# Will this change to a Trainium2 kernel pass its check?

The kernel runs 3 model parts in a row (mamba780, stable3, mt5d) on the 8 cores of one Trainium2 chip. It is written with Tile and Bass and kept as a source tree under src/, which a build step joins into one file. The check builds it, runs it in the instruction-level simulator with the race detector on, and compares the outputs with a reference. The source before the change passes.

## The change

~~~diff
--- a/src/main.py
+++ b/src/main.py
@@ -23,9 +23,5 @@
         for loads in (mamba_plan.small_loads, stable_plan.small_loads):
             for name, pieces in loads(k):
                 k.stream.start(name, pieces, "scalar")
-        consts.make(k)
-        consts.make_late(k)
-        schedule.mamba(k)
-        schedule.stable(k)
-        schedule.mt5(k)
+        schedule.run(k)
 
--- a/src/mamba780/inproj.py
+++ b/src/mamba780/inproj.py
@@ -1,23 +1,28 @@
 from src.common import pe
 from src.common.base import F32, FN, P
-from src.mamba780.config import CC, HEADS, KC, PIECE, T, UC
+from src.mamba780.config import CC, HEADS, KC, PIECE, PIECES, T, UC
 def steps(k):
     ps = k.bank(6, (P, HEADS), F32, "m_ps_dt")
     pe.chain(k, ps[:], [(k["m_ht"][:, c, :], k["m_wdt"][:, c, :]) for c in range(KC)])
     return ps
-def project(k, ps, name, chunks):
-    for c in range(KC):
-        for m in range(chunks):
-            opens = c == 0 and m % 4 == 0
-            weight = k[f"{name}{c // PIECE}"][:, c % PIECE, m * P : (m + 1) * P]
-            k.nc.tensor.matmul(ps[:, m, :], weight, k["m_ht"][:, c, :], start=opens, stop=c == KC - 1, skip_group_check=True)
+class Projection:
+    def __init__(self, k, name, bank, chunks):
+        self.k, self.name, self.chunks = k, name, chunks
+        self.ps = k.bank(bank, (P, chunks, T), F32, "ps_" + name)
+    def add(self, n):
+        k, weight = self.k, self.k[f"{self.name}{n}"]
+        for c in range(PIECE):
+            for m in range(self.chunks):
+                opens = n == 0 and c == 0 and m % 4 == 0
+                closes = n == PIECES - 1 and c == PIECE - 1
+                k.nc.tensor.matmul(self.ps[:, m, :], weight[:, c, m * P : (m + 1) * P], k["m_ht"][:, n * PIECE + c, :], start=opens, stop=closes, skip_group_check=True)
 def channels(k):
-    ps = k.bank(0, (P, UC, T), F32, "m_ps_u")
-    project(k, ps, "m_wu", UC)
-    k.nc.scalar.copy(k["m_ut"][:, :2, 3 : 3 + T], ps[:, :2, :])
-    k.nc.vector.tensor_copy(k["m_ut"][:, 2:, 3 : 3 + T], ps[:, 2:, :])
+    return Projection(k, "m_wu", 0, UC)
 def gate(k):
-    ps = k.bank(2, (P, CC, T), F32, "m_ps_z")
-    project(k, ps, "m_wz", CC)
-    k.nc.scalar.activation(out=k["m_gate"][:], in_=ps[:], func=FN.Silu)
+    return Projection(k, "m_wz", 2, CC)
+def keep_channels(k, u):
+    k.nc.scalar.copy(k["m_ut"][:, 4:, 3 : 3 + T], u.ps[:, 4:, :])
+    k.nc.vector.tensor_copy(k["m_ut"][:, :4, 3 : 3 + T], u.ps[:, :4, :])
+def keep_gate(k, z):
+    k.nc.scalar.activation(out=k["m_gate"][:], in_=z.ps[:], func=FN.Silu)
 
--- a/src/mamba780/norm.py
+++ b/src/mamba780/norm.py
@@ -1,25 +1,28 @@
 from src.common import pe
-from src.common.base import ALU, BF16, F32, FN, P, spread
+from src.common.base import ALU, BF16, F32, P, spread
 from src.common.norms import rms_scale
-from src.mamba780.config import CC, CH, D, EPS, HEADS, KC, T, TAPS, UC
-def vectors(k):
-    nc = k.nc
+from src.mamba780.config import CC, EPS, HEADS, KC, T, TAPS, UC
+def spread_vectors(k):
     ps = k.bank(3, (P, 3 * HEADS), F32, "m_ps_vec")
     pe.chain(k, ps[:], [(k["ones"][:1, :], k["m_small"][:])])
-    nc.vector.tensor_copy(k["m_vec"][:], ps[:])
+    k.nc.vector.tensor_copy(k["m_vec"][:], ps[:])
+def diagonals(k):
+    nc = k.nc
+    nc.gpsimd.memset(k["m_ut"][:, :, :3], 0.0)
     for half in range(2):
         rows = slice(64 * half, 64 * half + 64)
-        nc.vector.tensor_copy(k["m_scol"][rows, :], k["m_vec"][rows, 2 * HEADS + half :: 2])
-    col = k.bank(7, (P, 2, 512), BF16, "m_ps_col")
+        nc.gpsimd.tensor_copy(k["m_scol"][rows, :], k["m_vec"][rows, 2 * HEADS + half :: 2])
+    col = k.bank(7, (P, UC, TAPS), BF16, "m_ps_tap")
     for m in range(UC):
-        pe.flip(k, col[:, 0, TAPS * m : TAPS * m + TAPS], k["m_taps"][:, m * P : (m + 1) * P])
-    pe.flip(k, col[:, 1, :CC], k["m_go"][:])
-    nc.vector.tensor_copy(k["m_tcol"][:], col[:, 0, : UC * TAPS].rearrange("p (m j) -> p m j", j=TAPS))
-    nc.vector.tensor_copy(k["m_gcol"][:], col[:, 1, :CC])
+        pe.flip(k, col[:, m, :], k["m_taps"][:, m * P : (m + 1) * P])
+    nc.vector.tensor_copy(k["m_tcol"][:], col[:])
     for m in range(UC):
         nc.gpsimd.tensor_tensor(out=k["m_diag"][:, m], in0=spread(k["ident"][:], 1, TAPS), in1=spread(k["m_tcol"][:, m], 2, P), op=ALU.mult)
     nc.gpsimd.tensor_tensor(out=k["m_sdiag"][:], in0=spread(k["ident"][:], 1, CC), in1=spread(k["m_scol"][:], 2, P), op=ALU.mult)
-    nc.gpsimd.memset(k["m_ut"][:, :, :3], 0.0)
+def gain_columns(k):
+    col = k.bank(7, (P, CC), BF16, "m_ps_go")
+    pe.flip(k, col[:], k["m_go"][:])
+    k.nc.vector.tensor_copy(k["m_gcol"][:], col[:])
 def norm(k):
     nc = k.nc
     rms_scale(k, k["m_scale"][:], k["m_x"][:], k["m_junk"][:], EPS)
--- a/src/mamba780/outproj.py
+++ b/src/mamba780/outproj.py
@@ -33,7 +33,7 @@
         nc.vector.bn_stats(out=stat[:, 6 * n : 6 * n + 6], in_=out[:, a:b])
 def hand_over(k, every):
     exchange.gather(k, every[:].bitcast(F32), k["m_out"][FIRST:].bitcast(F32))
-    pe.warm(k, 4, k["m_mg"][:].rearrange("p c t -> p (c t)"), WARM)
+    pe.warm(k, 4, k["m_out"][:, :OUT], 2 * WARM)
 def store(k, every):
     first, out = k["m_first"], k.outs[0].rearrange("p (r n) -> p r n", r=8)
     k.nc.gpsimd.dma_start(out=out[FIRST:], in_=every[:, :, :OUT])
--- a/src/mamba780/plan.py
+++ b/src/mamba780/plan.py
@@ -6,21 +6,21 @@
     ("m_xs", (P, OUT), BF16, "boot", "mamba_out"),
     ("m_small", (1, 3 * HEADS), BF16, "boot", "mamba_in"),
     ("m_ga", (P, KC), BF16, "boot", "mamba_norm"),
-    ("m_go", (CC, P), BF16, "boot", "mamba_in"),
-    ("m_taps", (TAPS, UC * P), BF16, "boot", "mamba_in"),
+    ("m_go", (CC, P), BF16, "boot", "mamba_mix"),
+    ("m_taps", (TAPS, UC * P), BF16, "boot", "mamba_decay"),
     ("m_wdt", (P, KC, HEADS), BF16, "boot", "mamba_in"),
-    *((f"m_wu{n}", (P, PIECE, UC * P), BF16, "boot", "mamba_in") for n in range(PIECES)),
-    *((f"m_wz{n}", (P, PIECE, CH), BF16, "boot", "mamba_in") for n in range(PIECES)),
+    *((f"m_wu{n}", (P, PIECE, UC * P), BF16, "boot", "mamba_decay") for n in range(PIECES)),
+    *((f"m_wz{n}", (P, PIECE, CH), BF16, "boot", "mamba_mix") for n in range(PIECES)),
     ("m_wo", (P, CC, D), BF16, "boot", "mamba_out"),
     ("m_junk", (P, D), BF16, "mamba_norm", "mamba_norm"),
     ("m_xn", (P, D), BF16, "mamba_norm", "mamba_norm"),
     ("m_scale", (P, 1), F32, "mamba_norm", "mamba_norm"),
-    ("m_ht", (P, KC, T), BF16, "mamba_norm", "mamba_in"),
+    ("m_ht", (P, KC, T), BF16, "mamba_norm", "mamba_mix"),
     ("m_vec", (P, 3 * HEADS), F32, "mamba_norm", "mamba_decay"),
     ("m_gcol", (P, CC), F32, "mamba_norm", "mamba_mix"),
-    ("m_tcol", (P, UC, TAPS), BF16, "mamba_norm", "mamba_in"),
+    ("m_tcol", (P, UC, TAPS), BF16, "mamba_norm", "mamba_decay"),
     ("m_diag", (P, UC, TAPS, P), BF16, "mamba_norm", "mamba_conv"),
-    ("m_scol", (P, CC), F32, "mamba_norm", "mamba_in"),
+    ("m_scol", (P, CC), F32, "mamba_norm", "mamba_decay"),
     ("m_sdiag", (P, CC, P), BF16, "mamba_norm", "mamba_mix"),
     ("m_ut", (P, UC, T + 4), BF16, "boot", "mamba_conv"),
     ("m_gate", (P, CC, T), F32, "mamba_in", "mamba_mix"),
@@ -52,10 +52,11 @@
     yield "m_ga", one(i["mamba780_g_a"][:].rearrange("(p c) -> p c", p=P))
     yield "m_wdt", one(i["mamba780_w_dt"][:, :].rearrange("(p c) n -> p c n", p=P))
     yield "m_wz0", one(wz[:, parts[0], :])
+    taps = i["mamba780_taps"]
     for n, part in enumerate(parts):
         yield f"m_wu{n}", [(at[:, :, :CH], wu[:, part, ds(pid * CH, CH)]), (at[:, :, CH:], wu[:, part, 8 * CH :])]
-    taps = i["mamba780_taps"]
-    yield "m_taps", [(at[:, :CH], taps[:, ds(pid * CH, CH)]), (at[:, CH:], taps[:, 8 * CH :])]
+        if n == 0:
+            yield "m_taps", [(at[:, :CH], taps[:, ds(pid * CH, CH)]), (at[:, CH:], taps[:, 8 * CH :])]
     for n, part in enumerate(parts[1:]):
         yield f"m_wz{n + 1}", one(wz[:, part, :])
     yield "m_go", one(i["mamba780_g_o"][:].rearrange("(c p) -> c p", p=P))
--- a/src/schedule.py
+++ b/src/schedule.py
@@ -1,5 +1,5 @@
-from src.common import pe
-from src.common.base import F32, P
+from src.common import consts, pe
+from src.common.base import ENGINE, F32, P
 from src.mamba780 import conv, decay, inproj
 from src.mamba780 import mix as mamba_mix
 from src.mamba780 import norm as mamba_norm
@@ -15,23 +15,32 @@
     "mt5_self", "mt5_cross", "mt5_ffn", "end",
 ]
 def mamba(k):
-    pe.warm(k, 7, k["ones"][:], 36)
+    pe.warm(k, 7, k["ones"][:], 20)
     swap = mamba_out.open_exchange(k)
     k.enter("mamba_norm")
     mamba_norm.norm(k)
     k.enter("mamba_in")
-    dt = inproj.steps(k)
-    mamba_norm.vectors(k)
+    mamba_norm.spread_vectors(k)
+    steps = inproj.steps(k)
+    u, z = inproj.channels(k), inproj.gate(k)
+    z.add(0)
     k.enter("mamba_decay")
-    decay.step_sizes(k, dt)
+    decay.step_sizes(k, steps)
+    u.add(0)
+    mamba_norm.diagonals(k)
     decay.fades(k)
-    inproj.channels(k)
-    inproj.gate(k)
+    u.add(1)
+    u.add(2)
+    inproj.keep_channels(k, u)
     k.enter("mamba_conv")
+    z.add(1)
     conv.conv(k)
     k.enter("mamba_mix")
     mamba_mix.links(k)
     mamba_mix.values(k)
+    z.add(2)
+    inproj.keep_gate(k, z)
+    mamba_norm.gain_columns(k)
     mamba_mix.mix(k)
     k.enter("mamba_out")
     mamba_out.shares(k, swap)
@@ -47,17 +56,28 @@
     k.enter("stable_pairs")
     qkv.query(k)
     values.clear_pad(k)
+    k.enter("stable_t0")
+    first = [scores.products(k, 0, a) for a in range(2)]
+    scores.sums(k, 0, 0, first[0])
+    qkv.key_and_value(k)
+    scores.sums(k, 0, 1, first[1])
+    scores.softmax(k, 0)
     mix = k.bank(7, (P, HEADS * B), F32, "s_ps_mix")
-    for t in range(TILES):
-        k.enter(f"stable_t{t}")
+    for t in range(1, TILES + 1):
+        if t < TILES:
+            k.enter(f"stable_t{t}")
+            first = [scores.products(k, t, 0)]
+        values.weights(k, t - 1)
+        if t < TILES:
+            first.append(scores.products(k, t, 1))
+            for a in range(2):
+                scores.sums(k, t, a, first[a])
+        values.turn(k, t - 1)
+        if t < TILES:
+            scores.softmax(k, t)
+        values.mix(k, t - 1, mix)
         if t == 1:
             mamba_out.store(k, k["s_y0"])
-        s = scores.scores(k, t)
-        if t == 0:
-            qkv.key_and_value(k)
-        scores.softmax(k, t, s)
-        values.weights(k, t)
-        values.mix(k, t, mix)
     values.finish(k, mix)
     k.enter("stable_out")
     stable_out.send(k)
@@ -73,4 +93,11 @@
     cross.run(k)
     k.enter("mt5_ffn")
     ffn.run(k)
+def run(k):
+    with k.tc.manual_schedule(engines={ENGINE.PE, ENGINE.Activation, ENGINE.DVE, ENGINE.Pool}):
+        consts.make(k)
+        consts.make_late(k)
+        mamba(k)
+        stable(k)
+        mt5(k)
 
--- a/src/stable3/norm.py
+++ b/src/stable3/norm.py
@@ -42,7 +42,7 @@
             else:
                 nc.vector.tensor_scalar(out=out, in0=in_, scalar1=gain, scalar2=bias, op0=ALU.mult, op1=ALU.add)
 def plain_row(k):
-    nc, x = k.nc, k["s_x2"]
-    nc.gpsimd.tensor_copy(x[:, :WIDE].rearrange("p (r n) -> p r n", n=OUT), k["s_y0"][:, :, :OUT])
-    nc.gpsimd.tensor_copy(x[:, WIDE:], x[:, : D - WIDE])
+    act, x = k.nc.scalar, k["s_x2"]
+    act.copy(x[:, :WIDE].rearrange("p (r n) -> p r n", n=OUT), k["s_y0"][:, :, :OUT])
+    act.copy(x[:, WIDE:], x[:, : D - WIDE])
 
--- a/src/stable3/plan.py
+++ b/src/stable3/plan.py
@@ -7,9 +7,9 @@
     ("s_g", (2 * KC, P), BF16, "boot", "stable_norm"),
     ("s_turn", (1, 2 * TURN), BF16, "boot", "stable_norm"),
     ("s_wq", (P, KC, CH), BF16, "boot", "stable_pairs"),
-    ("s_wk", (P, KC, CH), BF16, "mamba_hand", "stable_t0"),
+    ("s_wk", (P, KC, CH), BF16, "stable_norm", "stable_t0"),
     ("s_wv", (P, KC, CH), BF16, "stable_norm", "stable_t0"),
-    *((f"s_k{t}{a}", (P, HALF, E), BF16, "stable_norm", f"stable_t{t}") for t in range(TILES) for a in range(2)),
+    *((f"s_k{t}{a}", (P, HALF, E), BF16, ("boot", "mamba_hand")[a] if t == 0 else "stable_norm", f"stable_t{t}") for t in range(TILES) for a in range(2)),
     *((f"s_v{t}{a}", (P, FILLED), BF16, "stable_norm" if t < 2 else "stable_t1", f"stable_t{t}") for t in range(TILES) for a in range(2)),
     ("s_wo", (E, 32, CH), BF16, "stable_t1", "stable_out"),
     ("s_gb", (P, 2, KC), F32, "mamba_norm", "stable_norm"),
@@ -37,13 +37,15 @@
 ]
 def loads(k):
     i = k.ins
-    for n in "qkv":
-        yield f"s_w{n}", [(at[:], i[f"stable3_w_{n}"][:, :].rearrange("(c p) n -> p c n", p=P))]
     past = i["stable3_k_past"].rearrange("b h s e -> (b h) s e").rearrange("(t p) s e -> t p s e", p=P)
     keys = [(f"s_k{t}{a}", [(at[:], past[t, :, a * HALF : (a + 1) * HALF, :])]) for t in range(TILES) for a in range(2)]
+    new = [(f"s_w{n}", [(at[:], i[f"stable3_w_{n}"][:, :].rearrange("(c p) n -> p c n", p=P))]) for n in "qkv"]
     past = i["stable3_v_past"].rearrange("b h (p i) e -> (b h p) (i e)", i=GROUP).rearrange("(o p) n -> p o n", p=P)
     values = [(f"s_v{n // 2}{n % 2}", [(at[:], past[:, n * BLOCK : (n + 1) * BLOCK, :])]) for n in range(2 * TILES)]
-    yield from keys[:4]
+    yield new[0]
+    yield from keys[:2]
+    yield from new[1:]
+    yield from keys[2:4]
     yield from values[:2]
     yield from keys[4:]
     yield from values[2:]
--- a/src/stable3/qkv.py
+++ b/src/stable3/qkv.py
@@ -2,7 +2,7 @@
 from src.common.base import ALU, AX, F32, P, spread
 from src.stable3.config import B, CH, E, HEADS, KC, TILES, TURN
 def project(k, n):
-    ps = k.bank(n + 1, (B, CH), F32, "s_ps_qkv")
+    ps = k.bank((1, 6, 7)[n], (B, CH), F32, "s_ps_qkv")
     pe.chain(k, ps[:], [(k["s_ht"][:, c, :], k["s_w" + "qkv"[n]][:, c, :]) for c in range(KC)])
     k.nc.scalar.copy(k["s_qkv"][:, n, :], ps[:])
 def pairs(k, first, count):
--- a/src/stable3/scores.py
+++ b/src/stable3/scores.py
@@ -1,24 +1,22 @@
 from src.common import pe
 from src.common.base import ALU, AX, F32, FN, P, spread
 from src.stable3.config import E, HALF, RUN, SCALE
-def scores(k, t):
-    nc = k.nc
-    q = spread(k["s_q"][:, t, :], 1, HALF)
-    for a in range(2):
-        prod = k[f"s_prod{a}"]
-        nc.vector.tensor_tensor(out=prod[:], in0=k[f"s_k{t}{a}"][:], in1=q, op=ALU.mult)
-        ps = k.bank(2 * a, (P, 2, 512), F32, "s_ps_s")
-        part = HALF // 2
-        for g in range(2):
-            rows = prod[:, g * part : (g + 1) * part]
-            out = ps[:, g, : part * RUN].rearrange("p (s e) -> p s e", e=RUN)
-            pe.chain(k, out, [(k["ident"][:], rows[:, :, e : e + RUN]) for e in range(0, E, RUN)])
-        sums = k["s_s"][:, t, a * HALF : (a + 1) * HALF].rearrange("p (g s) -> p g s", g=2)
-        nc.vector.tensor_reduce(out=sums, in_=ps[:, :, : part * RUN].rearrange("p g (s e) -> p g s e", e=RUN), axis=AX.X, op=ALU.add)
-    return k["s_s"][:, t, :]
-def softmax(k, t, s):
+def products(k, t, a):
+    prod, part = k[f"s_prod{a}"], HALF // 2
+    k.nc.vector.tensor_tensor(out=prod[:], in0=k[f"s_k{t}{a}"][:], in1=spread(k["s_q"][:, t, :], 1, HALF), op=ALU.mult)
+    ps = k.bank(2 * a, (P, 2, 512), F32, "s_ps_s")
+    for g in range(2):
+        rows = prod[:, g * part : (g + 1) * part]
+        out = ps[:, g, : part * RUN].rearrange("p (s e) -> p s e", e=RUN)
+        pe.chain(k, out, [(k["ident"][:], rows[:, :, e : e + RUN]) for e in range(0, E, RUN)])
+    return ps
+def sums(k, t, a, ps):
+    part = HALF // 2
+    out = k["s_s"][:, t, a * HALF : (a + 1) * HALF].rearrange("p (g s) -> p g s", g=2)
+    k.nc.vector.tensor_reduce(out=out, in_=ps[:, :, : part * RUN].rearrange("p g (s e) -> p g s e", e=RUN), axis=AX.X, op=ALU.add)
+def softmax(k, t):
     nc, soft = k.nc, k["s_soft"][:, t]
-    new = k["s_new"][:, t : t + 1]
+    s, new = k["s_s"][:, t, :], k["s_new"][:, t : t + 1]
     top, shift, total, fresh = (soft[:, n : n + 1] for n in range(4))
     nc.vector.tensor_reduce(out=top, in_=s, axis=AX.X, op=ALU.max)
     nc.vector.tensor_scalar(out=shift, in0=top, scalar1=new, scalar2=-SCALE, op0=ALU.max, op1=ALU.mult)
--- a/src/stable3/values.py
+++ b/src/stable3/values.py
@@ -3,18 +3,17 @@
 from src.stable3.config import BLOCK, E, FILLED, GROUP, HEADS, S
 def weights(k, t):
     nc, soft = k.nc, k["s_soft"][:, t]
-    inverse = soft[:, 4:5]
-    pm = k[f"s_pm{t % 2}"]
-    p = k["s_p"][:, t, :].rearrange("m (p i) -> m i p", i=GROUP)
+    inverse, p = soft[:, 4:5], k["s_p"][:, t, :]
+    nc.vector.tensor_scalar(out=p, in0=p, scalar1=inverse, scalar2=None, op0=ALU.mult)
+    out = k[f"s_pm{t % 2}"][:].rearrange("m i (g p) -> m i g p", g=GROUP)
     mask = spread(spread(k["octet"][:], 1, GROUP), 3, S // GROUP)
-    out = pm[:].rearrange("m i (g p) -> m i g p", g=GROUP)
-    nc.vector.tensor_scalar(out=k["s_p"][:, t, :], in0=k["s_p"][:, t, :], scalar1=inverse, scalar2=None, op0=ALU.mult)
-    nc.vector.tensor_tensor(out=out, in0=spread(p, 2, GROUP), in1=mask, op=ALU.mult)
+    nc.vector.tensor_tensor(out=out, in0=spread(p.rearrange("m (p i) -> m i p", i=GROUP), 2, GROUP), in1=mask, op=ALU.mult)
+    nc.vector.tensor_scalar(out=k["s_vs"][:, t, :E], in0=k["s_vn"][:, t, :], scalar1=soft[:, 3:4], scalar2=inverse, op0=ALU.mult, op1=ALU.mult)
+def turn(k, t):
     ps = k.bank(4 + t % 2, (P, GROUP, P), BF16, "s_ps_pt")
     for i in range(GROUP):
-        pe.flip(k, ps[:, i, :], pm[:, i, :])
-    nc.scalar.copy(k[f"s_pt{t % 2}"][:], ps[:])
-    nc.vector.tensor_scalar(out=k["s_vs"][:, t, :E], in0=k["s_vn"][:, t, :], scalar1=soft[:, 3:4], scalar2=inverse, op0=ALU.mult, op1=ALU.mult)
+        pe.flip(k, ps[:, i, :], k[f"s_pm{t % 2}"][:, i, :])
+    k.nc.scalar.copy(k[f"s_pt{t % 2}"][:], ps[:])
 def mix(k, t, ps):
     pe.chain(k, ps[:, t * P : (t + 1) * P], [(k["s_vs"][:, t, :], k["ident"][:])], first=t == 0, last=False)
     pt = k[f"s_pt{t % 2}"]
~~~

## Review

The diff moves many tile lifetimes in the two plan files and puts four engines under manual_schedule. The first question, from the lifetime tuples of the diff, is where src/ places tiles by phase, and where k.bank, k.enter, manual_schedule and the stream's start are defined.

~~~text
$ grep -rnE 'def (bank|enter|start|place|flip|chain|warm|gather|__getitem__)|manual_schedule|class |arena|PHASES' src
src/main.py:4:from src.common.arena import Arena
src/main.py:18:        arena = Arena(tc, schedule.STAGES, rows)
src/main.py:19:        arena.open(stack)
src/main.py:20:        k = Kernel(tc, ins, outs, arena)
src/common/base.py:12:class _At:
src/common/base.py:13:    def __getitem__(self, index):
src/common/arena.py:11:class Arena:
src/common/arena.py:39:        self.sbuf = stack.enter_context(self.tc.sbuf_pool(name="arena", bufs=1))
src/common/arena.py:41:    def __getitem__(self, name):
src/common/arena.py:46:    def bank(self, first, shape, dtype, name):
src/common/stream.py:5:class Stream:
src/common/stream.py:12:    def start(self, name, pieces, queue="sync"):
src/common/stream.py:23:        order, rows = self.k.arena.order, self.k.arena.rows
src/common/exchange.py:4:class Exchange:
src/common/exchange.py:15:def gather(k, every, mine):
src/common/pe.py:2:def chain(k, out, pairs, first=True, last=True):
src/common/pe.py:6:def warm(k, bank, view, n):
src/common/pe.py:10:def flip(k, out, in_):
src/common/kernel.py:1:class Kernel:
src/common/kernel.py:2:    def __init__(self, tc, ins, outs, arena):
src/common/kernel.py:3:        self.tc, self.nc, self.ins, self.outs, self.arena = tc, tc.nc, ins, outs, arena
src/common/kernel.py:5:    def enter(self, stage):
src/common/kernel.py:7:    def __getitem__(self, name):
src/common/kernel.py:8:        return self.arena[name]
src/common/kernel.py:9:    def bank(self, *args):
src/common/kernel.py:10:        return self.arena.bank(*args)
src/common/kernel.py:12:        return self.arena["eps"][:rows, {1e-5: 0, 1e-6: 1}[value]].unsqueeze(1)
src/build.py:3:The modules import each other as usual, by full path: "from src.common.arena import place", "from src.common import arena".
src/build.py:43:class Module:
src/build.py:112:            self.edit(n.lineno, line.index(n.name.encode(), line.index(b"class " if isinstance(n, ast.ClassDef) else b"def ", n.col_offset) + 4), n.name, self.prefix + n.name)
src/build.py:181:    def place(name):
~~~

The grep showed Arena at src/common/arena.py:11, its bank at line 46, Stream.start at src/common/stream.py:12 and Kernel.enter at src/common/kernel.py:5; no line of src/ before the change names manual_schedule. How does Arena turn a lifetime into bytes, and what does it do when a tile is fetched outside its lifetime or when a bank is opened twice?

~~~text
$ cat -n src/common/arena.py | sed -n '1,70p'
1	from src.common.base import P, WORD
2	SBUF_BYTES = 212_800
3	ALIGN = 64
4	BANK = 2048
5	BANKS = 8
6	def width(shape, dtype):
7	    n = WORD[dtype]
8	    for s in shape[1:]:
9	        n *= s
10	    return n
11	class Arena:
12	    def __init__(self, tc, stages, rows):
13	        self.tc, self.order = tc, {s: i for i, s in enumerate(stages)}
14	        self.rows = {r[0]: r for r in rows}
15	        assert len(self.rows) == len(rows), "a tile name is used twice"
16	        self.offset = self._place(rows)
17	        self.tiles, self.counts = {}, {}
18	    def _life(self, row):
19	        a, b = self.order[row[3]], self.order[row[4]]
20	        assert a <= b, row
21	        return a, b
22	    def _place(self, rows):
23	        offset, placed = {}, []
24	        for row in sorted(rows, key=lambda r: (-width(r[1], r[2]), self._life(r)[0])):
25	            size = -(-width(row[1], row[2]) // ALIGN) * ALIGN
26	            a, b = self._life(row)
27	            taken = sorted((o, o + s) for o, s, c, d in placed if a <= d and c <= b)
28	            at = 0
29	            for lo, hi in taken:
30	                if at + size <= lo:
31	                    break
32	                at = max(at, hi)
33	            assert at + size <= SBUF_BYTES, f"no room for {row[0]}: {at + size} bytes"
34	            offset[row[0]] = at
35	            placed.append((at, size, a, b))
36	        self.used = max(o + s for o, s, _, _ in placed)
37	        return offset
38	    def open(self, stack):
39	        self.sbuf = stack.enter_context(self.tc.sbuf_pool(name="arena", bufs=1))
40	        self.psum = stack.enter_context(self.tc.psum_pool(name="banks", bufs=1))
41	    def __getitem__(self, name):
42	        if name not in self.tiles:
43	            _, shape, dtype, _, _ = self.rows[name]
44	            self.tiles[name] = self.sbuf.tile(list(shape), dtype, name=name, offset=self.offset[name])
45	        return self.tiles[name]
46	    def bank(self, first, shape, dtype, name):
47	        n = self.counts[name] = self.counts.get(name, 0) + 1
48	        assert first * BANK + width(shape, dtype) <= BANKS * BANK and shape[0] <= P
49	        return self.psum.tile(list(shape), dtype, name=f"{name}_{n}", offset=first * BANK)
~~~

Arena fixes offsets at lines 22-37 from declared stages and creates a tile at its first fetch (lines 41-45); lines 46-49 make a fresh PSUM tile per bank call, with no stage check. Two hazards follow: a tile used outside its stages, and a bank reused while still read. Next, from k.stream.start in the diff: when are load tiles created and on which queues?

~~~text
$ cat -n src/common/stream.py | sed -n '1,60p'
1	from src.common.order import follow
2	PIECE = 1280
3	RING = 14
4	LOADED = 16
5	class Stream:
6	    def __init__(self, k, lists):
7	        self.k, self.waiting = k, [load for loads in lists for load in loads]
8	        self.ring = [k.tc.alloc_semaphore(f"load_{n}") for n in range(RING)]
9	        self.turn, self.held = 0, None
10	    def hold(self, arrived):
11	        self.held = arrived
12	    def start(self, name, pieces, queue="sync"):
13	        k, sem = self.k, self.ring[self.turn % RING]
14	        self.turn += 1
15	        tile = k[name]
16	        piece = PIECE if name.startswith("s_") else None
17	        with k.tc.tile_critical(name=f"load_{name}", done={(sem, LOADED * len(pieces)): [tile[:]]}) as section:
18	            for index, source in pieces:
19	                getattr(k.nc, queue).dma_start(out=tile[index], in_=source, max_dma_last_dim=piece).then_inc(sem, LOADED)
20	        if self.held is not None:
21	            follow(k, section, self.held.ins, "bulk load after a gather")
22	    def reach(self, stage):
23	        order, rows = self.k.arena.order, self.k.arena.rows
24	        now = [load for load in self.waiting if order[rows[load[0]][3]] <= order[stage]]
25	        self.waiting = [load for load in self.waiting if order[rows[load[0]][3]] > order[stage]]
26	        for load in now:
27	            self.start(*load)
~~~

Stream.start fetches the tile when the stage is reached (lines 15, 22-27) and shares RING = 14 semaphores among successive loads (lines 3, 13), so the reordered load lists shift which loads share a semaphore: a third hazard, for semaphores. The diff's new schedule.run calls mamba and stable, whose bodies the diff reorders. In what order do the stages and PSUM banks of the old src/schedule.py stand?

~~~text
$ cat -n src/schedule.py | sed -n '1,76p'
1	from src.common import pe
2	from src.common.base import F32, P
3	from src.mamba780 import conv, decay, inproj
4	from src.mamba780 import mix as mamba_mix
5	from src.mamba780 import norm as mamba_norm
6	from src.mamba780 import outproj as mamba_out
7	from src.mt5d import cross, ffn, memory, selfattn
8	from src.stable3 import norm as stable_norm
9	from src.stable3 import outproj as stable_out
10	from src.stable3 import qkv, scores, values
11	from src.stable3.config import B, HEADS, TILES
12	STAGES = [
13	    "boot", "mamba_norm", "mamba_in", "mamba_decay", "mamba_conv", "mamba_mix", "mamba_out", "mamba_hand",
14	    "stable_norm", "stable_qkv", "stable_pairs", "stable_t0", "stable_t1", "stable_t2", "stable_out",
15	    "mt5_self", "mt5_cross", "mt5_ffn", "end",
16	]
17	def mamba(k):
18	    pe.warm(k, 7, k["ones"][:], 36)
19	    swap = mamba_out.open_exchange(k)
20	    k.enter("mamba_norm")
21	    mamba_norm.norm(k)
22	    k.enter("mamba_in")
23	    dt = inproj.steps(k)
24	    mamba_norm.vectors(k)
25	    k.enter("mamba_decay")
26	    decay.step_sizes(k, dt)
27	    decay.fades(k)
28	    inproj.channels(k)
29	    inproj.gate(k)
30	    k.enter("mamba_conv")
31	    conv.conv(k)
32	    k.enter("mamba_mix")
33	    mamba_mix.links(k)
34	    mamba_mix.values(k)
35	    mamba_mix.mix(k)
36	    k.enter("mamba_out")
37	    mamba_out.shares(k, swap)
38	    mamba_out.project(k)
39	    k.enter("mamba_hand")
40	    mamba_out.hand_over(k, k["s_y0"])
41	def stable(k):
42	    stable_norm.vectors(k)
43	    stable_norm.norm(k)
44	    k.enter("stable_norm")
45	    stable_norm.plain_row(k)
46	    k.enter("stable_qkv")
47	    k.enter("stable_pairs")
48	    qkv.query(k)
49	    values.clear_pad(k)
50	    mix = k.bank(7, (P, HEADS * B), F32, "s_ps_mix")
51	    for t in range(TILES):
52	        k.enter(f"stable_t{t}")
53	        if t == 1:
54	            mamba_out.store(k, k["s_y0"])
55	        s = scores.scores(k, t)
56	        if t == 0:
57	            qkv.key_and_value(k)
58	        scores.softmax(k, t, s)
59	        values.weights(k, t)
60	        values.mix(k, t, mix)
61	    values.finish(k, mix)
62	    k.enter("stable_out")
63	    stable_out.send(k)
64	    memory.transpose(k)
65	    stable_out.project(k)
66	    stable_out.hand_over(k)
67	    memory.keys(k)
68	    stable_out.store(k)
69	def mt5(k):
70	    k.enter("mt5_self")
71	    selfattn.run(k, memory.values)
72	    k.enter("mt5_cross")
73	    cross.run(k)
74	    k.enter("mt5_ffn")
75	    ffn.run(k)
~~~

Most of the lifetimes that the diff edits lie in src/mamba780/plan.py. Which stages do the tiles around the hunk declare, among them those that the diff does not print?

~~~text
$ cat -n src/mamba780/plan.py | sed -n '1,66p'
1	from src.common.base import BF16, F32, P, at, ds
2	from src.mamba780.config import CC, CH, D, HEADS, KC, OUT, PACK, PIECE, PIECES, SLOT, T, TAPS, UC
3	from src.stable3.config import FIRST
4	ROWS = [
5	    ("m_x", (P, D), BF16, "boot", "mamba_norm"),
6	    ("m_xs", (P, OUT), BF16, "boot", "mamba_out"),
7	    ("m_small", (1, 3 * HEADS), BF16, "boot", "mamba_in"),
8	    ("m_ga", (P, KC), BF16, "boot", "mamba_norm"),
9	    ("m_go", (CC, P), BF16, "boot", "mamba_in"),
10	    ("m_taps", (TAPS, UC * P), BF16, "boot", "mamba_in"),
11	    ("m_wdt", (P, KC, HEADS), BF16, "boot", "mamba_in"),
12	    *((f"m_wu{n}", (P, PIECE, UC * P), BF16, "boot", "mamba_in") for n in range(PIECES)),
13	    *((f"m_wz{n}", (P, PIECE, CH), BF16, "boot", "mamba_in") for n in range(PIECES)),
14	    ("m_wo", (P, CC, D), BF16, "boot", "mamba_out"),
15	    ("m_junk", (P, D), BF16, "mamba_norm", "mamba_norm"),
16	    ("m_xn", (P, D), BF16, "mamba_norm", "mamba_norm"),
17	    ("m_scale", (P, 1), F32, "mamba_norm", "mamba_norm"),
18	    ("m_ht", (P, KC, T), BF16, "mamba_norm", "mamba_in"),
19	    ("m_vec", (P, 3 * HEADS), F32, "mamba_norm", "mamba_decay"),
20	    ("m_gcol", (P, CC), F32, "mamba_norm", "mamba_mix"),
21	    ("m_tcol", (P, UC, TAPS), BF16, "mamba_norm", "mamba_in"),
22	    ("m_diag", (P, UC, TAPS, P), BF16, "mamba_norm", "mamba_conv"),
23	    ("m_scol", (P, CC), F32, "mamba_norm", "mamba_in"),
24	    ("m_sdiag", (P, CC, P), BF16, "mamba_norm", "mamba_mix"),
25	    ("m_ut", (P, UC, T + 4), BF16, "boot", "mamba_conv"),
26	    ("m_gate", (P, CC, T), F32, "mamba_in", "mamba_mix"),
27	    ("m_step", (P, 4, HEADS), F32, "mamba_decay", "mamba_mix"),
28	    ("m_dta", (P, HEADS), F32, "mamba_decay", "mamba_decay"),
29	    ("m_nrun", (P, HEADS), F32, "mamba_decay", "mamba_decay"),
30	    ("m_fade", (P, HEADS, T), BF16, "mamba_decay", "mamba_mix"),
31	    ("m_us", (P, UC, T), BF16, "mamba_conv", "mamba_mix"),
32	    ("m_link", (P, HEADS, T), BF16, "mamba_mix", "mamba_mix"),
33	    ("m_vdt", (P, CH), BF16, "mamba_mix", "mamba_mix"),
34	    ("m_y", (P, CC, T), F32, "mamba_mix", "mamba_mix"),
35	    ("m_sq", (P, CC, T), BF16, "mamba_mix", "mamba_mix"),
36	    ("m_mg", (P, CC, T), BF16, "mamba_mix", "mamba_hand"),
37	    ("m_ss", (P, 1), F32, "mamba_mix", "mamba_out"),
38	    ("m_part", (P, 8, PACK), BF16, "mamba_out", "mamba_out"),
39	    ("m_all", (P, 8, PACK), BF16, "boot", "mamba_out"),
40	    ("m_rms", (P, 1), F32, "mamba_out", "mamba_out"),
41	    ("m_out", (P, SLOT), BF16, "mamba_out", "stable_t1"),
42	    ("m_first", (FIRST, 8, OUT), BF16, "stable_t1", "stable_t1"),
43	]
44	def loads(k):
45	    i, pid = k.ins, k.pid("sync")
46	    def one(source):
47	        return [(at[:], source)]
48	    wu = i["mamba780_w_u"].rearrange("(p c) n -> p c n", p=P)
49	    wz = i["mamba780_w_z"].rearrange("(p c) n -> p c n", p=P)
50	    parts = [slice(n * PIECE, (n + 1) * PIECE) for n in range(PIECES)]
51	    yield "m_x", one(i["mamba780_x"][:, :])
52	    yield "m_ga", one(i["mamba780_g_a"][:].rearrange("(p c) -> p c", p=P))
53	    yield "m_wdt", one(i["mamba780_w_dt"][:, :].rearrange("(p c) n -> p c n", p=P))
54	    yield "m_wz0", one(wz[:, parts[0], :])
55	    for n, part in enumerate(parts):
56	        yield f"m_wu{n}", [(at[:, :, :CH], wu[:, part, ds(pid * CH, CH)]), (at[:, :, CH:], wu[:, part, 8 * CH :])]
57	    taps = i["mamba780_taps"]
58	    yield "m_taps", [(at[:, :CH], taps[:, ds(pid * CH, CH)]), (at[:, CH:], taps[:, 8 * CH :])]
59	    for n, part in enumerate(parts[1:]):
60	        yield f"m_wz{n + 1}", one(wz[:, part, :])
61	    yield "m_go", one(i["mamba780_g_o"][:].rearrange("(c p) -> c p", p=P))
62	    yield "m_wo", one(i["mamba780_w_o"][:, :].rearrange("(c p) n -> p c n", p=P))
63	    yield "m_xs", one(i["mamba780_x"][:, ds(pid * OUT, OUT)])
64	def small_loads(k):
65	    names = ("dt_bias", "a_log", "skip")
66	    yield "m_small", [(at[:, n * HEADS : (n + 1) * HEADS], k.ins[f"mamba780_{name}"][:].unsqueeze(0)) for n, name in enumerate(names)]
~~~

The old schedule opens s_ps_mix on bank 7 before tile 0 (line 50) and reduces scores before key_and_value (lines 55-57); src/mamba780/plan.py printed all mamba lifetimes. The diff now holds first[1], in banks 2 and 3, across key_and_value. Which banks do src/stable3/qkv.py's project and pairs open, and does one of them cover banks 2 or 3?

~~~text
$ cat -n src/stable3/qkv.py | sed -n '1,50p'
1	from src.common import pe
2	from src.common.base import ALU, AX, F32, P, spread
3	from src.stable3.config import B, CH, E, HEADS, KC, TILES, TURN
4	def project(k, n):
5	    ps = k.bank(n + 1, (B, CH), F32, "s_ps_qkv")
6	    pe.chain(k, ps[:], [(k["s_ht"][:, c, :], k["s_w" + "qkv"[n]][:, c, :]) for c in range(KC)])
7	    k.nc.scalar.copy(k["s_qkv"][:, n, :], ps[:])
8	def pairs(k, first, count):
9	    ps = k.bank(4, (P, TILES, 512), F32, "s_ps_pair")
10	    row = ps[:, :, : count * E].rearrange("p t (n e) -> p t n e", e=E)
11	    for t in range(TILES):
12	        pe.chain(k, row[:, t], [(k["pick"][:, t, h, :], k["s_qkv"][:, first : first + count, h * E : (h + 1) * E]) for h in range(HEADS)])
13	    return row
14	def rotate(k, row, out):
15	    nc, rot, cs = k.nc, k["s_rot"], k["s_cs"]
16	    lo, hi, turn = slice(0, TURN), slice(TURN, 2 * TURN), slice(0, 2 * TURN)
17	    def table(n, part):
18	        return spread(cs[:, n, part], 1, TILES)
19	    nc.scalar.copy(out[:, :, 2 * TURN :], row[:, :, 2 * TURN :])
20	    nc.vector.tensor_tensor(out=rot[:, 0], in0=row[:, :, turn], in1=table(0, turn), op=ALU.mult)
21	    nc.vector.tensor_tensor(out=rot[:, 1, :, lo], in0=row[:, :, hi], in1=table(1, lo), op=ALU.mult)
22	    nc.vector.tensor_tensor(out=rot[:, 1, :, hi], in0=row[:, :, lo], in1=table(1, hi), op=ALU.mult)
23	    nc.vector.tensor_tensor(out=out[:, :, turn], in0=rot[:, 0], in1=rot[:, 1], op=ALU.add)
24	def query(k):
25	    project(k, 0)
26	    rotate(k, pairs(k, 0, 1)[:, :, 0], k["s_q"])
27	def key_and_value(k):
28	    nc = k.nc
29	    project(k, 1)
30	    project(k, 2)
31	    row = pairs(k, 1, 2)
32	    rotate(k, row[:, :, 0], k["s_kn"])
33	    nc.scalar.copy(k["s_vn"][:], row[:, :, 1])
34	    nc.vector.tensor_tensor(out=k["s_kn"][:], in0=k["s_kn"][:], in1=k["s_q"][:], op=ALU.mult)
35	    nc.vector.tensor_reduce(out=k["s_new"][:], in_=k["s_kn"][:], axis=AX.X, op=ALU.add)
~~~

Lines 5 and 9 show pairs from bank 4 over TILES banks and the old projections on banks 1 to 3, which the diff moves to 1, 6 and 7, so banks 2 and 3 stay clear. The diff's loop calls values.mix for t-1 after entering stage t, for t below TILES. Which stages, in src/stable3/plan.py, bound the s_v, s_pm, s_pt and s_vs tiles?

~~~text
$ cat -n src/stable3/plan.py | sed -n '1,58p'
1	from src.common.base import BF16, F32, P, at
2	from src.mamba780.config import SLOT
3	from src.stable3.config import B, BLOCK, CH, D, E, FILLED, GROUP, HALF, HEADS, KC, S, TILES, TURN, WIDE
4	ROWS = [
5	    ("s_y0", (B, 8, SLOT), BF16, "mamba_hand", "stable_t1"),
6	    ("s_x2", (B, D), BF16, "stable_norm", "stable_out"),
7	    ("s_g", (2 * KC, P), BF16, "boot", "stable_norm"),
8	    ("s_turn", (1, 2 * TURN), BF16, "boot", "stable_norm"),
9	    ("s_wq", (P, KC, CH), BF16, "boot", "stable_pairs"),
10	    ("s_wk", (P, KC, CH), BF16, "mamba_hand", "stable_t0"),
11	    ("s_wv", (P, KC, CH), BF16, "stable_norm", "stable_t0"),
12	    *((f"s_k{t}{a}", (P, HALF, E), BF16, "stable_norm", f"stable_t{t}") for t in range(TILES) for a in range(2)),
13	    *((f"s_v{t}{a}", (P, FILLED), BF16, "stable_norm" if t < 2 else "stable_t1", f"stable_t{t}") for t in range(TILES) for a in range(2)),
14	    ("s_wo", (E, 32, CH), BF16, "stable_t1", "stable_out"),
15	    ("s_gb", (P, 2, KC), F32, "mamba_norm", "stable_norm"),
16	    ("s_cs", (P, 2, 2 * TURN), F32, "mamba_norm", "stable_t0"),
17	    ("s_stat", (B, 27, 6), F32, "mamba_hand", "stable_norm"),
18	    ("s_mean", (B, 4), F32, "mamba_hand", "stable_norm"),
19	    ("s_xn", (B, WIDE), BF16, "mamba_hand", "stable_norm"),
20	    ("s_ht", (P, KC, B), BF16, "mamba_hand", "stable_t0"),
21	    ("s_qkv", (B, 3, CH), BF16, "stable_pairs", "stable_t0"),
22	    ("s_rot", (P, 2, TILES, 2 * TURN), F32, "stable_pairs", "stable_t0"),
23	    ("s_q", (P, TILES, E), BF16, "stable_pairs", "stable_t2"),
24	    ("s_kn", (P, TILES, E), F32, "stable_t0", "stable_t0"),
25	    ("s_vn", (P, TILES, E), F32, "stable_t0", "stable_t2"),
26	    ("s_new", (P, TILES), F32, "stable_t0", "stable_t2"),
27	    *((f"s_prod{a}", (P, HALF, E), BF16, "stable_pairs", "stable_t2") for a in range(2)),
28	    ("s_s", (P, TILES, S), F32, "stable_t0", "stable_t2"),
29	    ("s_soft", (P, TILES, 8), F32, "stable_t0", "stable_t2"),
30	    ("s_p", (P, TILES, S), BF16, "stable_t0", "stable_t2"),
31	    *((f"s_{n}{a}", (P, GROUP, P), BF16, "stable_t0", "stable_t2") for n in ("pm", "pt") for a in range(2)),
32	    ("s_vs", (P, TILES, P), BF16, "stable_t0", "stable_t2"),
33	    ("s_mix", (E, HEADS, B), BF16, "stable_t2", "stable_out"),
34	    ("s_all", (E, 8, HEADS * B), BF16, "stable_t1", "stable_out"),
35	    ("s_out", (B, CH), BF16, "stable_out", "stable_out"),
36	    ("s_every", (B, 8, CH), BF16, "stable_out", "mt5_self"),
37	]
38	def loads(k):
39	    i = k.ins
40	    for n in "qkv":
41	        yield f"s_w{n}", [(at[:], i[f"stable3_w_{n}"][:, :].rearrange("(c p) n -> p c n", p=P))]
42	    past = i["stable3_k_past"].rearrange("b h s e -> (b h) s e").rearrange("(t p) s e -> t p s e", p=P)
43	    keys = [(f"s_k{t}{a}", [(at[:], past[t, :, a * HALF : (a + 1) * HALF, :])]) for t in range(TILES) for a in range(2)]
44	    past = i["stable3_v_past"].rearrange("b h (p i) e -> (b h p) (i e)", i=GROUP).rearrange("(o p) n -> p o n", p=P)
45	    values = [(f"s_v{n // 2}{n % 2}", [(at[:], past[:, n * BLOCK : (n + 1) * BLOCK, :])]) for n in range(2 * TILES)]
46	    yield from keys[:4]
47	    yield from values[:2]
48	    yield from keys[4:]
49	    yield from values[2:]
50	    yield "s_wo", [(at[:], i["stable3_w_o"][:, :].rearrange("(h e) n -> e h n", e=E))]
51	def small_loads(k):
52	    i = k.ins
53	    yield "s_g", [(at[n * KC : (n + 1) * KC], i[f"stable3_{name}_a"][:].rearrange("(c p) -> c p", p=P)) for n, name in enumerate("gb")]
54	    yield "s_turn", [(at[:, :TURN], i["stable3_cos"][:, :]), (at[:, TURN:], i["stable3_sin"][:, :])]
~~~

src/stable3/plan.py line 13 ends s_v00 and s_v01 at stable_t0 and begins s_v20 and s_v21 at stable_t1, so the diff's mix(0) after enter stable_t1 reads tiles past their stage. The diff also keeps the z bank 2 open from mamba_in to mamba_mix. Which bank calls and sizes in src/ fall between?

~~~text
$ grep -rnE '\.bank\(|def bank|stream\.reach|^(D|T|CH|CC|UC|KC|PIECE|PIECES|HEADS|TAPS|E|HALF|S|GROUP|BLOCK|FILLED|TILES)(, [A-Z]+)* =|pe\.warm' src
src/stable3/norm.py:8:    g = k.bank(6, (P, 2 * KC), BF16, "s_ps_g")
src/stable3/norm.py:11:    ps = k.bank(6, (P, 2 * TURN), F32, "s_ps_turn")
src/stable3/norm.py:34:        ps = k.bank(bank, (P, b - a, B), BF16, "s_ps_ht")
src/stable3/config.py:5:KC = D // 128
src/stable3/config.py:7:HEADS, E, S = 4, 80, 128
src/stable3/config.py:8:CH = HEADS * E
src/stable3/config.py:9:TILES = 3
src/stable3/config.py:13:GROUP = 8
src/stable3/config.py:14:BLOCK = 8
src/stable3/config.py:16:HALF = 64
src/stable3/config.py:17:FILLED = BLOCK * GROUP * E
src/stable3/values.py:13:    ps = k.bank(4 + t % 2, (P, GROUP, P), BF16, "s_ps_pt")
src/stable3/outproj.py:8:    ps = k.bank(0, (B, CH), F32, "s_ps_out")
src/stable3/scores.py:10:        ps = k.bank(2 * a, (P, 2, 512), F32, "s_ps_s")
src/stable3/qkv.py:5:    ps = k.bank(n + 1, (B, CH), F32, "s_ps_qkv")
src/stable3/qkv.py:9:    ps = k.bank(4, (P, TILES, 512), F32, "s_ps_pair")
src/mamba780/mix.py:5:    ps = k.bank(7, (P, T), F32, "m_ps_link")
src/mamba780/mix.py:9:    ps = k.bank(3, (P, CC, P), BF16, "m_ps_val")
src/mamba780/mix.py:17:    ps = k.bank(6, (P, CC, T), F32, "m_ps_mix")
src/mamba780/mix.py:26:    ss = k.bank(7, (P, 1), F32, "m_ps_ss")
src/mamba780/norm.py:7:    ps = k.bank(3, (P, 3 * HEADS), F32, "m_ps_vec")
src/mamba780/norm.py:13:    col = k.bank(7, (P, 2, 512), BF16, "m_ps_col")
src/mamba780/norm.py:29:        ps = k.bank(4 + half, (P, KC // 2, T), BF16, "m_ps_ht")
src/mamba780/config.py:2:T, D, INNER, STATE = 128, 1536, 3072, 128
src/mamba780/config.py:3:KC = D // 128
src/mamba780/config.py:4:PIECES = 3
src/mamba780/config.py:5:PIECE = KC // PIECES
src/mamba780/config.py:6:HEADS, E = 6, 64
src/mamba780/config.py:7:CH = HEADS * E
src/mamba780/config.py:8:CC = CH // 128
src/mamba780/config.py:9:UC = CC + 2
src/mamba780/config.py:10:TAPS = 4
src/mamba780/inproj.py:5:    ps = k.bank(6, (P, HEADS), F32, "m_ps_dt")
src/mamba780/inproj.py:15:    ps = k.bank(0, (P, UC, T), F32, "m_ps_u")
src/mamba780/inproj.py:20:    ps = k.bank(2, (P, CC, T), F32, "m_ps_z")
src/mamba780/decay.py:17:    run = k.bank(6, (P, HEADS), F32, "m_ps_run")
src/mamba780/decay.py:20:    ps = k.bank(4, (P, HEADS, T), F32, "m_ps_fade")
src/mamba780/conv.py:5:    ps = k.bank(0, (P, UC, T), F32, "m_ps_conv")
src/mamba780/outproj.py:15:        ps = k.bank(n, (T, PAIR), F32, "m_ps_share")
src/mamba780/outproj.py:22:    pe.warm(k, 4, k["m_mg"][:].rearrange("p c t -> p (c t)"), WARM)
(71 lines in all)
~~~

The list showed conv on banks 0-1, values on 3, fades on 4-5, mix on 6, links on 7: with CC = 3 and T = 128, z needs 3*128*4 = 1536 bytes, bank 2 alone; TILES = 3 keeps pairs on banks 4-6. It did not show enter; stream.py's reach stays the link. For s_v00 past its stage: which src/mt5d rows begin at stable_t1 or before, and how wide?

~~~text
$ grep -rnE '"(boot|mamba_[a-z]+|stable_[a-z0-9]+|mt5_self)", *"?|^[A-Z][A-Z0-9_]*(, [A-Z0-9_]+)* = [0-9A-Z]' src/mt5d
src/mt5d/config.py:2:T, D, M = 96, 768, 640
src/mt5d/config.py:3:KC = D // 128
src/mt5d/config.py:4:HEADS, E = 3, 64
src/mt5d/config.py:5:CH = HEADS * E
src/mt5d/config.py:6:GROUPS = 4
src/mt5d/config.py:7:MC = M // 128
src/mt5d/config.py:8:FF = 2048 // 8
src/mt5d/config.py:9:FC = FF // 128
src/mt5d/config.py:10:HALF = D // 2
src/mt5d/config.py:11:SCALE = 0.125
src/mt5d/config.py:12:EPS = 1e-6
src/mt5d/plan.py:4:    ("t_mem", (P, MC, D), BF16, "stable_t1", "stable_out"),
src/mt5d/plan.py:5:    ("t_wck", (P, KC, CH), BF16, "stable_t1", "stable_out"),
src/mt5d/plan.py:6:    ("t_wcv", (P, KC, CH), BF16, "stable_t1", "mt5_self"),
src/mt5d/plan.py:7:    ("t_g", (P, 3, KC), BF16, "stable_t1", "mt5_self"),
src/mt5d/plan.py:8:    ("t_wq", (P, KC, CH), BF16, "stable_t2", "mt5_self"),
src/mt5d/plan.py:9:    ("t_wk", (P, KC, CH), BF16, "stable_t2", "mt5_self"),
src/mt5d/plan.py:10:    ("t_wv", (P, KC, CH), BF16, "stable_t2", "mt5_self"),
src/mt5d/plan.py:11:    ("t_wo", (P, GROUPS, 2, D), BF16, "stable_t2", "mt5_self"),
src/mt5d/plan.py:12:    ("t_wcq", (P, KC, CH), BF16, "stable_t2", "mt5_cross"),
src/mt5d/plan.py:13:    ("t_wco", (P, GROUPS, 2, D), BF16, "stable_out", "mt5_cross"),
src/mt5d/plan.py:14:    ("t_wg", (P, KC, FF), BF16, "stable_out", "mt5_ffn"),
src/mt5d/plan.py:15:    ("t_wu", (P, KC, FF), BF16, "stable_out", "mt5_ffn"),
src/mt5d/plan.py:16:    ("t_wd", (P, 8 * FC, D), BF16, "stable_out", "mt5_ffn"),
src/mt5d/plan.py:17:    ("t_memT", (P, KC, MC, P), BF16, "stable_out", "mt5_self"),
src/mt5d/plan.py:18:    ("t_ck", (E, HEADS, M), BF16, "stable_out", "mt5_cross"),
src/mt5d/plan.py:19:    ("t_cv", (P, MC, CH), BF16, "stable_out", "mt5_cross"),
src/mt5d/plan.py:20:    ("t_gain", (P, 3, KC), F32, "stable_out", "mt5_ffn"),
src/mt5d/plan.py:21:    ("t_mix", (P, 2, T), BF16, "stable_out", "mt5_cross"),
src/mt5d/plan.py:22:    ("t_x1", (T, D), F32, "mt5_self", "mt5_cross"),
src/mt5d/plan.py:28:    ("t_k", (E, HEADS, T), BF16, "mt5_self", "mt5_self"),
src/mt5d/plan.py:29:    ("t_v", (T, CH), BF16, "mt5_self", "mt5_self"),
src/mt5d/plan.py:30:    ("t_s", (T, HEADS, T), F32, "mt5_self", "mt5_self"),
src/mt5d/plan.py:31:    ("t_p", (T, HEADS, T), BF16, "mt5_self", "mt5_self"),
src/mt5d/plan.py:32:    ("t_pt", (T, HEADS, T), BF16, "mt5_self", "mt5_self"),
~~~

t_mem starts at stable_t1 with 5*768*2 = 7680 bytes and is placed after the wider s_wo, t_wo, t_wco and the s_k1 and s_k2 tiles; first fit likely sets it on s_v00, at 99840, which the diff's mix(0) reads after that stage opens. What do the libraries say of reading a tile whose bytes a later tile at a fixed offset took over?

~~~text
$ grep -rnE '(overlap|released|use.after|stale|no longer (live|valid)).*(tile|pool|release|offset|alloc)|(tile|pool|alloc).*(overlap|after release|released|stale)' lib/concourse
(library or docs, not printed)
~~~

The search pointed to line 3614 of lib/concourse/tile_autobufs.py, a message about live tiles that overlap, and to line 3791 of that file, a comment on allocations and earlier releases that overlap. Does a placement on a tile with a later use get refused there or merely ordered?

~~~text
$ cat -n lib/concourse/tile_autobufs.py | sed -n '3560,3638p'
(library or docs, not printed)
~~~

Lines 3592-3619 hold an assertion of the autobufs sweep against placing a tile on bytes that a live tile still occupies; they do not show whether the scheduler delays the load of a tile placed by offset, and the life's bounds stay unseen. Under the diff's manual_schedule, which omits the sync queue, do the docs say that an allocation at an offset waits for an earlier tile's last use, and how done counts on reused semaphores are kept apart?

~~~text
$ grep -rnE 'manual_schedule|[Pp]inned|offset=|fixed (offset|address)|done=|last (use|access|reader).*(tile|release)|releas.*last (use|access|reader)' docs
(library or docs, not printed)
~~~

The docs lines, cut short, say that offset tiles may overlap with waits added at a tile's first write, that done counts start at section entry so that sections can share a semaphore, and that manual_schedule keeps data waits. They do not show how a tile's last use is found.

## Verdict

1. The change fixes program order on four engines, opens z early, reorders loads, and moves values.mix(t-1) after enter of stage t.
2. Mamba tiles: the new last stages in src/mamba780/plan.py cover the diff's moved calls: m_wu and m_taps to mamba_decay, m_wz, m_ht and m_go to mamba_mix.
3. PSUM: z needs 3*128*4 = 1536 bytes, bank 2 alone; conv lies on banks 0-1, values on 3, fades on 4-5, mix on 6, links on 7. In tile 0, first[1] holds banks 2-3 while project uses 6 and 7 and pairs 4-6 (qkv.py:9); the old n + 1 would have hit 2 and 3.
4. Heaviest risk: s_v00 ends at stable_t0, yet mix(0) follows enter stable_t1, which starts t_mem; arena.py:22-37 likely puts both at 99840. Before, mix(0) preceded that stage. The load is on sync, outside the manual engines, and mix(0) needs nothing from t_mem, so the load likely waits for mix(0) without a cycle. The scheduler lines that would prove it were not read. Open, weighed as benign.
5. Semaphores: the ring of 14 shifts; done counts start at section entry, so sharing is allowed by the docs; the lowering stays unread.
6. Open too: bodies of pe.warm, values.mix and the exchange. Likely passes.

Forecast: passes.

## The check

~~~text
tile_stack_mamba780_stable3_mt5d.py: 34 modules, 1067 lines
Relative error of output 0 in the simulator: 4.145e-03
Relative error of output 1 in the simulator: 5.260e-03
Relative error of output 2 in the simulator: 8.105e-03
1 passed
~~~

## What the pass rests on

The check passed with relative errors of 4.145e-03, 5.260e-03 and 8.105e-03, so the load over s_v00 did no harm there, though the output does not show why. The clearest guard read is the bank choice in src/stable3/qkv.py's project, since first[1] stays open on banks 2 and 3. Does the kernel still build with the old n + 1 under the fixed order?

The banks 1, 6 and 7 in project keep the key and value projections off banks 2 and 3, which first[1] holds until scores.sums(k, 0, 1). With n + 1, project(k, 1) on PE needs bank 2 and must wait for that reduction. On DVE, manual_schedule keeps the reduction behind the rotation in key_and_value, which needs project(k, 1) through s_qkv and pairs. The wait for the bank and the fixed DVE order close a cycle, so Tile's scheduler should stop at the build on tile slots.

~~~diff
--- a/src/stable3/qkv.py
+++ b/src/stable3/qkv.py
@@ -2,7 +2,7 @@
 from src.common.base import ALU, AX, F32, P, spread
 from src.stable3.config import B, CH, E, HEADS, KC, TILES, TURN
 def project(k, n):
-    ps = k.bank((1, 6, 7)[n], (B, CH), F32, "s_ps_qkv")
+    ps = k.bank(n + 1, (B, CH), F32, "s_ps_qkv")
     pe.chain(k, ps[:], [(k["s_ht"][:, c, :], k["s_w" + "qkv"[n]][:, c, :]) for c in range(KC)])
     k.nc.scalar.copy(k["s_qkv"][:, n, :], ps[:])
 def pairs(k, first, count):
~~~

Deadlock at the build: Tile's scheduler likely reports an s_ps_qkv tile on bank 2 waiting for the release of an s_ps_s tile, whose reader on DVE stands behind the rotation of the new keys.

~~~text
tile_stack_mamba780_stable3_mt5d.py: 34 modules, 1067 lines
E   concourse.bass_interp.DeadlockException: Deadlock detected!
E   Tile t_mem_917 (needed by I-2199, InstRemoteWaitInc from src/common/stream.py:17) is waiting for a slot of tag 'offset=99840 bytes=7680 bufs=1 align_bytes=32' of pool 'arena' (bufs=1); live tiles on the bytes of that tag's free slots: s_v00_706.
E   Tile t_wck_922 (needed by I-2204, InstRemoteWaitInc from src/common/stream.py:17) is waiting for a slot of tag 'offset=113664 bytes=2304 bufs=1 align_bytes=32' of pool 'arena' (bufs=1); live tiles on the bytes of that tag's free slots: s_v01_711.
E   Tile t_wcv_927 (needed by I-2209, InstRemoteWaitInc from src/common/stream.py:17) is waiting for a slot of tag 'offset=115968 bytes=2304 bufs=1 align_bytes=32' of pool 'arena' (bufs=1); live tiles on the bytes of that tag's free slots: s_v01_711.
E   Tile t_wq_1134 (needed by I-2219, InstRemoteWaitInc from src/common/stream.py:17) is waiting for a slot of tag 'offset=118272 bytes=2304 bufs=1 align_bytes=32' of pool 'arena' (bufs=1); live tiles on the bytes of that tag's free slots: s_v01_711, s_v10_726.
E   Tile t_wk_1139 (needed by I-2224, InstRemoteWaitInc from src/common/stream.py:17) is waiting for a slot of tag 'offset=120576 bytes=2304 bufs=1 align_bytes=32' of pool 'arena' (bufs=1); live tiles on the bytes of that tag's free slots: s_v10_726.
E   Tile t_wv_1144 (needed by I-2229, InstRemoteWaitInc from src/common/stream.py:17) is waiting for a slot of tag 'offset=122880 bytes=2304 bufs=1 align_bytes=32' of pool 'arena' (bufs=1); live tiles on the bytes of that tag's free slots: s_v10_726.
E   Tile t_wcq_1155 (needed by I-2239, InstRemoteWaitInc from src/common/stream.py:17) is waiting for a slot of tag 'offset=125184 bytes=2304 bufs=1 align_bytes=32' of pool 'arena' (bufs=1); live tiles on the bytes of that tag's free slots: s_v10_726.
E   Tile t_wco_1492 (needed by I-2244, InstRemoteWaitInc from src/common/stream.py:17) is waiting for a slot of tag 'offset=57344 bytes=12288 bufs=1 align_bytes=32' of pool 'arena' (bufs=1); live tiles on the bytes of that tag's free slots: s_k10_696, s_k11_701.
E   Tile s_v21_907 (needed by I-2189, InstRemoteWaitInc from src/common/stream.py:17) is waiting for a slot of tag 'offset=10240 bytes=10240 bufs=1 align_bytes=32' of pool 'arena' (bufs=1); live tiles on the bytes of that tag's free slots: s_wk_686.
E   Tile s_wo_912 (needed by I-2194, InstRemoteWaitInc from src/common/stream.py:17) is waiting for a slot of tag 'offset=24576 bytes=20480 bufs=1 align_bytes=32' of pool 'arena' (bufs=1); live tiles on the bytes of that tag's free slots: s_wk_686, s_wv_691.
E   Tile t_wg_1498 (needed by I-2249, InstRemoteWaitInc from src/common/stream.py:17) is waiting for a slot of tag 'offset=86272 bytes=3072 bufs=1 align_bytes=32' of pool 'arena' (bufs=1); live tiles on the bytes of that tag's free slots: s_k20_716.
E   Tile t_wu_1503 (needed by I-2254, InstRemoteWaitInc from src/common/stream.py:17) is waiting for a slot of tag 'offset=89344 bytes=3072 bufs=1 align_bytes=32' of pool 'arena' (bufs=1); live tiles on the bytes of that tag's free slots: s_k20_716, s_k21_721.
E   Tile t_g_932 (needed by I-2214, InstRemoteWaitInc from src/common/stream.py:17) is waiting for a slot of tag 'offset=166400 bytes=64 bufs=1 align_bytes=32' of pool 'arena' (bufs=1); live tiles on the bytes of that tag's free slots: s_ht_658.
E   Tile m_first_1127 (needed by I-1129, InstRemoteDMABroadcastHostgenTriggerAnt from src/common/exchange.py:8) is waiting for a slot of tag 'offset=20480 bytes=3072 bufs=1 align_bytes=32' of pool 'arena' (bufs=1); live tiles on the bytes of that tag's free slots: s_wk_686.
E   Tile s_ps_qkv_2_824 (needed by I-825, InstMatmult from src/common/pe.py:5) is waiting for a slot of tag 'offset=4096 bytes=2048 bufs=1 align_bytes=32' of pool 'banks' (bufs=1); live tiles on the bytes of that tag's free slots: s_ps_s_2_805.
E   If tiles on the same bytes must be live at the same time, give one of them other bytes, for example with offset= or a larger ring window.
Core 0 deadlocked waiting for tile slot t_mem_917 (space=SB, bytes=983040, tag=Some("offset=99840 bytes=7680 bufs=1 align_bytes=32_arena_95")) in I-2199
Core 0 deadlocked waiting for tile slot t_wck_922 (space=SB, bytes=294912, tag=Some("offset=113664 bytes=2304 bufs=1 align_bytes=32_arena_95")) in I-2204
Core 0 deadlocked waiting for tile slot t_wcv_927 (space=SB, bytes=294912, tag=Some("offset=115968 bytes=2304 bufs=1 align_bytes=32_arena_95")) in I-2209
Core 0 deadlocked waiting for tile slot t_wq_1134 (space=SB, bytes=294912, tag=Some("offset=118272 bytes=2304 bufs=1 align_bytes=32_arena_95")) in I-2219
Core 0 deadlocked waiting for tile slot t_wk_1139 (space=SB, bytes=294912, tag=Some("offset=120576 bytes=2304 bufs=1 align_bytes=32_arena_95")) in I-2224
Core 0 deadlocked waiting for tile slot t_wv_1144 (space=SB, bytes=294912, tag=Some("offset=122880 bytes=2304 bufs=1 align_bytes=32_arena_95")) in I-2229
Core 0 deadlocked waiting for tile slot t_wcq_1155 (space=SB, bytes=294912, tag=Some("offset=125184 bytes=2304 bufs=1 align_bytes=32_arena_95")) in I-2239
Core 0 deadlocked waiting for tile slot t_wco_1492 (space=SB, bytes=1572864, tag=Some("offset=57344 bytes=12288 bufs=1 align_bytes=32_arena_95")) in I-2244
Core 0 deadlocked waiting for tile slot s_v21_907 (space=SB, bytes=1310720, tag=Some("offset=10240 bytes=10240 bufs=1 align_bytes=32_arena_95")) in I-2189
Core 0 deadlocked waiting for tile slot s_wo_912 (space=SB, bytes=2621440, tag=Some("offset=24576 bytes=20480 bufs=1 align_bytes=32_arena_95")) in I-2194
Core 0 deadlocked waiting for tile slot t_wg_1498 (space=SB, bytes=393216, tag=Some("offset=86272 bytes=3072 bufs=1 align_bytes=32_arena_95")) in I-2249
Core 0 deadlocked waiting for tile slot t_wu_1503 (space=SB, bytes=393216, tag=Some("offset=89344 bytes=3072 bufs=1 align_bytes=32_arena_95")) in I-2254
Core 0 deadlocked waiting for tile slot t_g_932 (space=SB, bytes=8192, tag=Some("offset=166400 bytes=64 bufs=1 align_bytes=32_arena_95")) in I-2214
Core 0 deadlocked waiting for tile slot m_first_1127 (space=SB, bytes=393216, tag=Some("offset=20480 bytes=3072 bufs=1 align_bytes=32_arena_95")) in I-1129
Core 0 deadlocked waiting for tile slot s_ps_qkv_2_824 (space=PSUM, bytes=262144, tag=Some("offset=4096 bytes=2048 bufs=1 align_bytes=32_banks_98")) in I-825
(cores stuck: [0]; every core's waits and its program are in check.log)
1 failed
~~~

## Why

In src/stable3/qkv.py the change puts the key and value projections on banks 6 and 7, while first[1] holds banks 2 and 3 until scores.sums for a = 1, which the new src/schedule.py writes after key_and_value. With only n + 1 restored, the build deadlocked: s_ps_qkv_2 at offset 4096 (bank 2) waited for the live s_ps_s_2. The DVE reduction that reads s_ps_s_2 stands, in the order fixed by manual_schedule, behind a rotation that depends on that projection. No run drops manual_schedule alone or isolates the load of t_mem over s_v00 or the semaphore ring. Banks 2 and 3 held in the source before the change, with tile 0's reductions written before the two projections; with one written after them under the fixed order, banks 6 and 7 held and banks 2 and 3 deadlocked.

Read before the verdict: src/common/arena.py:1-70, src/common/stream.py:1-60, src/schedule.py:1-76, src/mamba780/plan.py:1-66, src/stable3/qkv.py:1-50, src/stable3/plan.py:1-58, lib/concourse/tile_autobufs.py:3560-3638.
